# Will this change to a Trainium2 kernel pass its check?

The kernel runs 3 model parts in a row (dino, conformer, roberta) on the 8 cores of one Trainium2 chip. It is written with Tile and Bass and kept as a source tree under src/, which a build step joins into one file. The check builds it, runs it in the instruction-level simulator with the race detector on, and compares the outputs with a reference. The source before the change passes.

## The change

~~~diff
--- a/src/roberta/orders.py
+++ b/src/roberta/orders.py
@@ -15,8 +15,8 @@
     mix(A, 0), turn_top(B, 0), copy_top(B, 0), PV(A, 1), turn_mix(A, 0), copy_mix(A, 0, on=ACT),
     ST(B, 0), exps(B, 0), mix(A, 1), turn_mix(A, 1), copy_mix(A, 1), O(A, 0, 0), O(A, 0, 1),
     send_O(A, 0, on=ACT), O(A, 2, 0), O(A, 2, 1), send_O(A, 2, on=ACT), top(B, 1), turn_top(B, 1),
-    O(A, 3, 0), copy_top(B, 1), own_z(A, 0), own_z(A, 2), ST(B, 1), exps(B, 1), PV(B, 0), O(A, 3, 1), mix(B, 0), send_O(A, 3, on=ACT),
-    own_z(A, 3), turn_mix(B, 0), copy_mix(B, 0, on=ACT), PV(B, 1), mix(B, 1), add(A, 0), w(28), norm_columns, turn_mix(B, 1),
+    O(A, 3, 0), copy_top(B, 1), own_z(A, 0), own_z(A, 2), ST(B, 1), exps(B, 1), PV(B, 0),
+    O(A, 3, 1), mix(B, 0), send_O(A, 3, on=ACT), own_z(A, 3), turn_mix(B, 0), copy_mix(B, 0, on=ACT), PV(B, 1), mix(B, 1), add(A, 0), w(28), norm_columns, turn_mix(B, 1),
     copy_mix(B, 1, on=ACT), O(B, 1, 0), O(B, 1, 1), send_O(B, 1, on=ACT), add(A, 2), add(A, 3), root(A, on=ACT),
     O(B, 0, 0), O(B, 0, 1), send_O(B, 0, on=ACT), gelu_table, scale(A, 0), warm(2), turn(A, 0), scale(A, 1), turn(A, 1),
     read(A, 4, on=ACT), turn(A, 2), read(A, 0), read(A, 6), read(A, 1), read(A, 7), read(A, 2), read(A, 3),
@@ -38,9 +38,8 @@
         Q_out(B, 1, on=ACT), PV(A, 1), mix(A, 1), turn_mix(A, 0), copy_mix(A, 0, on=ACT), ST(B, 0), exps(B, 0),
         S(B, 1), turn_mix(A, 1), copy_mix(A, 1), O(A, 0, 0), O(A, 0, 1), send_O(A, 0, on=ACT),
         O(A, 2, 0), O(A, 2, 1), send_O(A, 2, on=ACT), top(B, 1), turn_top(B, 1), O(A, 3, 0),
-        copy_top(B, 1), own_z(A, 0), own_z(A, 2), ST(B, 1), exps(B, 1), PV(B, 0), O(A, 3, 1), mix(B, 0), send_O(A, 3, on=ACT), own_z(A, 3), add(A, 0),
-        turn_mix(B, 0), copy_mix(B, 0, on=ACT),
-        warm(1), PV(B, 1), mix(B, 1), warm(1), turn_mix(B, 1), copy_mix(B, 1, on=ACT), add(A, 2),
+        copy_top(B, 1), own_z(A, 0), own_z(A, 2), ST(B, 1), exps(B, 1), PV(B, 0), O(A, 3, 1), mix(B, 0),
+        send_O(A, 3, on=ACT), own_z(A, 3), add(A, 0), turn_mix(B, 0), copy_mix(B, 0, on=ACT), warm(1), PV(B, 1), mix(B, 1), warm(1), turn_mix(B, 1), copy_mix(B, 1, on=ACT), add(A, 2),
         add(A, 3), root(A, on=ACT), scale(A, 0), scale(A, 1), O(B, 1, 0), O(B, 1, 1), send_O(B, 1, on=ACT), gelu_table,
         O(B, 0, 0), O(B, 0, 1), turn(A, 0), turn(A, 1), turn(A, 2), read(A, 0), send_OR(B, 0), w(behind_B), read(A, 1),
         read(A, 6), read(A, 2), read(A, 7), read(A, 4, on=ACT), read(A, 5, on=ACT), read(A, 3), up1(A),
~~~

## Review

The diff re-wraps two lists of steps in src/roberta/orders.py; read name by name, both sides seem to hold the same steps in the same order. Do the lines of the file match the diff's old side, and is any text there sensitive to line breaks?

~~~text
$ cat -n src/roberta/orders.py | sed -n '1,75p'
1	from src.roberta.steps import (
2	    A, ACT, add, B, bias_columns, copy_mix, copy_top, exp_table, exps, f_add, f_read, f_residual, f_root, f_scale,
3	    f_turn, first_residual, gelu, gelu_table, K, K_out, mix, norm_columns, O, own, own_out, peer, peer_out, POOL,
4	    own_z, PV, Q, Q_out, read, root, S, scale, send_down, send_O, send_OR, ST, top, turn, turn_mix, turn_top, up1, up2,
5	    V, V_out, w, warm,
6	)
7	FIRST = (
8	    bias_columns, peer("w_k", 0), peer("w_q", 0), peer("w_k", 1), peer("w_q", 1), own_out("w_k"),
9	    own_out("w_q", on=ACT), w(10), exp_table, peer("w_k", 2), peer("w_k", 3), peer_out("w_k"), peer("w_q", 2),
10	    peer("w_q", 3), peer_out("w_q", on=ACT), own("w_v", 0), own("w_v", 1),
11	    S(A, 1), top(A, 1), S(A, 0), own("w_v", 2), own("w_v", 3), own_out("w_v", on=ACT), peer("w_v", 0),
12	    peer("w_v", 1), turn_top(A, 1), top(A, 0), turn_top(A, 0), copy_top(A, 0), S(B, 0), top(B, 0), ST(A, 0),
13	    exps(A, 0), copy_top(A, 1, on=ACT), peer("w_v", 2), peer("w_v", 3), peer_out("w_v", on=ACT), ST(A, 1),
14	    exps(A, 1), S(B, 1), PV(A, 0), first_residual(A), first_residual(B),
15	    mix(A, 0), turn_top(B, 0), copy_top(B, 0), PV(A, 1), turn_mix(A, 0), copy_mix(A, 0, on=ACT),
16	    ST(B, 0), exps(B, 0), mix(A, 1), turn_mix(A, 1), copy_mix(A, 1), O(A, 0, 0), O(A, 0, 1),
17	    send_O(A, 0, on=ACT), O(A, 2, 0), O(A, 2, 1), send_O(A, 2, on=ACT), top(B, 1), turn_top(B, 1),
18	    O(A, 3, 0), copy_top(B, 1), own_z(A, 0), own_z(A, 2), ST(B, 1), exps(B, 1), PV(B, 0), O(A, 3, 1), mix(B, 0), send_O(A, 3, on=ACT),
19	    own_z(A, 3), turn_mix(B, 0), copy_mix(B, 0, on=ACT), PV(B, 1), mix(B, 1), add(A, 0), w(28), norm_columns, turn_mix(B, 1),
20	    copy_mix(B, 1, on=ACT), O(B, 1, 0), O(B, 1, 1), send_O(B, 1, on=ACT), add(A, 2), add(A, 3), root(A, on=ACT),
21	    O(B, 0, 0), O(B, 0, 1), send_O(B, 0, on=ACT), gelu_table, scale(A, 0), warm(2), turn(A, 0), scale(A, 1), turn(A, 1),
22	    read(A, 4, on=ACT), turn(A, 2), read(A, 0), read(A, 6), read(A, 1), read(A, 7), read(A, 2), read(A, 3),
23	    up1(A), read(A, 5, on=ACT), up2(A, 0), up2(A, 1), up2(A, 2), gelu(A, 4), gelu(A, 5), gelu(A, 6), gelu(A, 0),
24	    gelu(A, 1), gelu(A, 7), up2(A, 3), gelu(A, 12), gelu(A, 8), gelu(A, 9), gelu(A, 2), gelu(A, 3), gelu(A, 13),
25	    gelu(A, 10), gelu(A, 14), gelu(A, 15), gelu(A, 11),
26	)
27	def attention(first, behind_B):
28	    return (
29	        send_down(B, 3), V(A, 0), Q(A, 2), w(first), Q(A, 0), K(A, 2), V(A, 1), K(A, 0), V(A, 2), Q(A, 1),
30	        K(A, 1), Q(A, 3), Q_out(A, 0, on=ACT), f_add(B, 0), f_add(B, 2), f_add(B, 3), f_root(B, on=ACT), f_scale(B, 0),
31	        f_turn(B, 0), f_scale(B, 1), V(A, 3), f_turn(B, 1), f_read(B, 4, on=ACT), K(A, 3), f_turn(B, 2),
32	        f_residual(B, on=POOL), f_read(B, 5, on=ACT), K_out(A, 1, on=ACT), f_read(B, 0), f_read(B, 1), V(B, 0),
33	        f_read(B, 2), f_read(B, 3), f_read(B, 6), f_read(B, 7), K(B, 2), K(B, 3), V_out(A), K(B, 0), K(B, 1),
34	        Q_out(A, 1), K_out(B, 1), V(B, 1), S(A, 1), K_out(A, 0, on=ACT), K_out(B, 0, on=ACT), top(A, 1), S(A, 0),
35	        top(A, 0), V(B, 2), Q(B, 0), Q(B, 1), Q_out(B, 0, on=ACT), V(B, 3), V_out(B, on=ACT),
36	        turn_top(A, 1), turn_top(A, 0), copy_top(A, 0), copy_top(A, 1, on=ACT), S(B, 0), top(B, 0), ST(A, 0),
37	        exps(A, 0), ST(A, 1), exps(A, 1), Q(B, 2), turn_top(B, 0), copy_top(B, 0), PV(A, 0), mix(A, 0), Q(B, 3),
38	        Q_out(B, 1, on=ACT), PV(A, 1), mix(A, 1), turn_mix(A, 0), copy_mix(A, 0, on=ACT), ST(B, 0), exps(B, 0),
39	        S(B, 1), turn_mix(A, 1), copy_mix(A, 1), O(A, 0, 0), O(A, 0, 1), send_O(A, 0, on=ACT),
40	        O(A, 2, 0), O(A, 2, 1), send_O(A, 2, on=ACT), top(B, 1), turn_top(B, 1), O(A, 3, 0),
41	        copy_top(B, 1), own_z(A, 0), own_z(A, 2), ST(B, 1), exps(B, 1), PV(B, 0), O(A, 3, 1), mix(B, 0), send_O(A, 3, on=ACT), own_z(A, 3), add(A, 0),
42	        turn_mix(B, 0), copy_mix(B, 0, on=ACT),
43	        warm(1), PV(B, 1), mix(B, 1), warm(1), turn_mix(B, 1), copy_mix(B, 1, on=ACT), add(A, 2),
44	        add(A, 3), root(A, on=ACT), scale(A, 0), scale(A, 1), O(B, 1, 0), O(B, 1, 1), send_O(B, 1, on=ACT), gelu_table,
45	        O(B, 0, 0), O(B, 0, 1), turn(A, 0), turn(A, 1), turn(A, 2), read(A, 0), send_OR(B, 0), w(behind_B), read(A, 1),
46	        read(A, 6), read(A, 2), read(A, 7), read(A, 4, on=ACT), read(A, 5, on=ACT), read(A, 3), up1(A),
47	        up2(A, 0), gelu(A, 0), gelu(A, 1), gelu(A, 2), gelu(A, 3), up2(A, 1), gelu(A, 4), up2(A, 2), gelu(A, 8),
48	        gelu(A, 9), gelu(A, 5), gelu(A, 10), up2(A, 3), gelu(A, 11), gelu(A, 6), gelu(A, 7), gelu(A, 12),
49	        gelu(A, 13), gelu(A, 14), gelu(A, 15),
50	    )
~~~

Lines 18-19 and 41-43 match the old side, and the re-wrapped tuples keep each name, argument and comma in place, so the step order is equal. Remaining hazard: code whose behaviour depends on line numbers or line length of orders.py. Does src/ use line numbers, frames, source text or hashes?

~~~text
$ grep -rnE 'lineno|inspect|_getframe|traceback|getsource|readlines|splitlines|read_text|open\(|hash|linecache|co_name|__code__' src
src/dino/plan.py:64:    k.exchange.open(FIRST_BLOCK, [k.h, k.gotA, k.gotB])
src/dino/plan.py:92:    k.exchange.open(SECOND_BLOCK + k.onward.sems, [k.h2all, k.parts_got, *k.onward.shared])
src/common/exchange.py:17:    def open(self, block, shared):
src/build.py:14:NAME = (SRC / "NAME").read_text().strip()
src/build.py:45:        self.name, self.text = name, path_of(name).read_text()
src/build.py:53:                sys.exit(f"{path_of(name)}:{n.lineno}: import src modules at the top of the file, by full path")
src/build.py:59:                            sys.exit(f"{path_of(name)}:{n.lineno}: write 'import {a.name} as x'")
src/build.py:64:                        self.names[a.asname or a.name] = (n.module, a.name, n.lineno)
src/build.py:85:        at = f"{path_of(self.name)}:{getattr(n, 'lineno', 0)}"
src/build.py:87:            assert isinstance(n.ctx, ast.Load) and n.lineno == n.end_lineno, f"{at}: not supported"
src/build.py:89:            self.edits.append((n.lineno, n.col_offset, n.end_col_offset, new))
src/build.py:95:                self.edit(n.lineno, n.col_offset, n.id, new)
src/build.py:103:                        self.edits.append((a.lineno, a.col_offset, a.end_col_offset, f"{a.name} as {self.prefix}{short}"))
src/build.py:105:                        self.edits.append((a.lineno, a.col_offset, a.end_col_offset, f"{a.name}, {short} as {self.prefix}{short}"))
src/build.py:108:            self.edits.append((n.lineno, n.col_offset, n.end_col_offset, "global " + ", ".join(self.prefix + x for x in n.names)))
src/build.py:111:            line = self.text.split("\n")[n.lineno - 1].encode()
src/build.py:112:            self.edit(n.lineno, line.index(n.name.encode(), line.index(b"class " if isinstance(n, ast.ClassDef) else b"def ", n.col_offset) + 4), n.name, self.prefix + n.name)
src/build.py:151:            lines[n.lineno - 1 : n.end_lineno] = [b""] * (n.end_lineno - n.lineno + 1)
src/roberta/plan.py:45:    k.exchange.open(BLOCK, [*k.recv, k.rows_out.image, image])
src/conformer/plan.py:54:    c.exchange.open(FIRST_BLOCK, [*recv, *c.part1.values(), image])
src/conformer/plan.py:61:    c.exchange.open(SECOND_BLOCK + c.onward.sems, shared)
~~~

The old and new step order in src/roberta/orders.py is equal, so a difference could come from code that keys on source lines. Does lib/concourse read line numbers or frames?

~~~text
$ grep -rnE 'lineno|_getframe|getsource|linecache|currentframe' lib/concourse
(library or docs, not printed)
~~~

The other side to open is who consumes these tuples. Where are FIRST and attention used?

~~~text
$ grep -rnE 'FIRST|attention|orders' src
src/dino/down.py:13:FIRST_STEPS = interleave(range(ONWARD_TILES), 4)
src/dino/down.py:80:    for m, part in FIRST_STEPS:
src/dino/config.py:30:V_FIRST = 3
src/dino/side_jobs.py:4:from src.dino.config import E, G, H, KT, NC, NT, TG, V_FIRST
src/dino/side_jobs.py:21:        self.v_job = {(t, h): 0 for t in range(V_FIRST) for h in range(H)}
src/dino/side_jobs.py:61:    for t in range(V_FIRST, NT):
src/dino/guard.py:91:def exact_attention(k):
src/dino/plan.py:10:STAGES = ("ln1", "attention", "oproj", "ln2", "gate_up", "down", "hand_over")
src/dino/plan.py:15:    "dino.att": Span(59392, 75104, "ln1", "attention"),
src/dino/plan.py:17:    "dino.exps": Span(134496, 12288, "attention", "attention"),
src/dino/plan.py:18:    "dino.exact": Span(146784, 16832, "attention", "attention"),
src/dino/plan.py:21:    "dino.x2": Span(163616, 6912, "attention", "gate_up"),
src/dino/plan.py:22:    "dino.exact_more": Span(170528, 5440, "attention", "attention"),
src/dino/plan.py:39:    "attention": {"score0": Banks(0, 2), "score1": Banks(2, 2), "acc": Banks(4, 3), "side": Banks(7)},
src/dino/plan.py:48:FIRST_BLOCK = Block(*(f"chunk{c}" for c in range(NC)), "mixA", "mixB", "sent")
src/dino/plan.py:57:def attention_tiles(k):
src/dino/plan.py:64:    k.exchange.open(FIRST_BLOCK, [k.h, k.gotA, k.gotB])
src/dino/plan.py:77:def fill_attention_tiles(k):
src/dino/attention.py:6:from src.dino.guard import exact_attention
src/dino/attention.py:62:def attention(k):
src/dino/attention.py:65:    exact_attention(k)
src/dino/attention.py:96:    with k.tc.tile_critical(name="attention", done=done):
src/dino/ln1.py:8:    BIAS_K01, BIAS_Q01, BIAS_QK2, BIAS_V01, BIAS_V2, CHUNKS, D, EPS, HD, KT, NC, T, V_FIRST, chunk_row,
src/dino/ln1.py:12:from src.dino.plan import attention_tiles, fill_attention_tiles, keep_tiles
src/dino/ln1.py:70:    attention_tiles(k)
src/dino/ln1.py:79:    fill_attention_tiles(k)
src/dino/ln1.py:167:    v = [EarlyV(k, t) for t in range(V_FIRST)]
src/dino/ln1.py:185:    for t in range(2, V_FIRST):
src/schedule.py:8:from src.conformer.attend import attention as conformer_attention
src/schedule.py:15:from src.dino.attention import attention as dino_attention
src/schedule.py:30:FIRST_BURST = 18
src/schedule.py:43:    enter("attention")
src/schedule.py:44:    dino_attention(d)
src/schedule.py:67:            conformer_attention(c)
src/schedule.py:83:    m.stream.burst(FIRST_BURST)
src/roberta/layers.py:5:from src.roberta.orders import FIRST, attention
src/roberta/layers.py:101:            steps(*FIRST)
src/roberta/layers.py:104:            steps(*attention(18, 10))
src/roberta/steps.py:2:from src.roberta.attention import Attention
src/roberta/orders.py:7:FIRST = (
(44 lines in all)
~~~

In src/, the lineno hits all lie in src/build.py, and src/roberta/layers.py lines 5, 101 and 104 use the tuples. Does build.py's per-line renaming keep working when names move to another or a longer line?

~~~text
$ cat -n src/build.py | sed -n '78,157p'
78	    def edit(self, line, col, old, new):
79	        if new != old:
80	            self.edits.append((line, col, old, new))
81	
82	    def visit(self, n, scopes, top):
83	        """scopes: the local names of the enclosing functions; top: whether n runs when the module is loaded."""
84	        local = lambda name: any(name in s for s in scopes)
85	        at = f"{path_of(self.name)}:{getattr(n, 'lineno', 0)}"
86	        if isinstance(n, ast.Attribute) and isinstance(n.value, ast.Name) and n.value.id in self.modules and not local(n.value.id):
87	            assert isinstance(n.ctx, ast.Load) and n.lineno == n.end_lineno, f"{at}: not supported"
88	            home, new = load(self.modules[n.value.id]).resolve(n.attr, at)
89	            self.edits.append((n.lineno, n.col_offset, n.end_col_offset, new))
90	            top and self.strong.add(home)
91	            return
92	        if isinstance(n, ast.Name):
93	            if not local(n.id) and (n.id in self.own or n.id in self.names):
94	                home, new = self.resolve(n.id, at)
95	                self.edit(n.lineno, n.col_offset, n.id, new)
96	                top and self.strong.add(home)
97	            return
98	        if isinstance(n, (ast.Import, ast.ImportFrom)):
99	            if not scopes and self.prefix:
100	                for a in n.names:
101	                    short = (a.asname or a.name).split(".")[0]
102	                    if a.asname or "." not in a.name:
103	                        self.edits.append((a.lineno, a.col_offset, a.end_col_offset, f"{a.name} as {self.prefix}{short}"))
104	                    else:
105	                        self.edits.append((a.lineno, a.col_offset, a.end_col_offset, f"{a.name}, {short} as {self.prefix}{short}"))
106	            return
107	        if isinstance(n, ast.Global):
108	            self.edits.append((n.lineno, n.col_offset, n.end_col_offset, "global " + ", ".join(self.prefix + x for x in n.names)))
109	            return
110	        if isinstance(n, (ast.FunctionDef, ast.AsyncFunctionDef, ast.ClassDef)) and not local(n.name) and n.name in self.own:
111	            line = self.text.split("\n")[n.lineno - 1].encode()
112	            self.edit(n.lineno, line.index(n.name.encode(), line.index(b"class " if isinstance(n, ast.ClassDef) else b"def ", n.col_offset) + 4), n.name, self.prefix + n.name)
113	        if isinstance(n, FUNCS):
114	            a = n.args
115	            args = [*a.posonlyargs, *a.args, *a.kwonlyargs, *filter(None, (a.vararg, a.kwarg))]
116	            outer = [*a.defaults, *filter(None, a.kw_defaults), *getattr(n, "decorator_list", ())]
117	            outer += [x for x in (*(y.annotation for y in args), getattr(n, "returns", None)) if x]
118	            for x in outer:
119	                self.visit(x, scopes, top)
120	            body = n.body if isinstance(n.body, list) else [n.body]
121	            mine = bound(body) | {x.arg for x in args}
122	            mine -= {g for x in ast.walk(n) if isinstance(x, ast.Global) for g in x.names}
123	            inner = [s for s in scopes if not isinstance(s, frozenset)] + [mine]
124	            for x in body:
125	                self.visit(x, inner, False)
126	        elif isinstance(n, ast.ClassDef):
127	            for x in (*n.bases, *n.keywords, *n.decorator_list):
128	                self.visit(x, scopes, top)
129	            for x in n.body:
130	                self.visit(x, [*scopes, frozenset(bound(n.body))], top)
131	        elif isinstance(n, COMPS):
132	            self.visit(n.generators[0].iter, scopes, top)
133	            mine = {x.id for g in n.generators for x in ast.walk(g.target) if isinstance(x, ast.Name)}
134	            inner = [s for s in scopes if not isinstance(s, frozenset)] + [mine]
135	            for x in ast.iter_child_nodes(n):
136	                if x is n.generators[0]:
137	                    for y in (x.target, *x.ifs):
138	                        self.visit(y, inner, top)
139	                else:
140	                    self.visit(x, inner, top)
141	        else:
142	            for x in ast.iter_child_nodes(n):
143	                self.visit(x, scopes, top)
144	
145	    def joined(self):
146	        lines = [x.encode() for x in self.text.rstrip("\n").split("\n")]
147	        for line, col, old, new in sorted(set(self.edits), reverse=True):
148	            end = old if isinstance(old, int) else col + len(old.encode())
149	            lines[line - 1] = lines[line - 1][:col] + new.encode() + lines[line - 1][end:]
150	        for n in self.drop:
151	            lines[n.lineno - 1 : n.end_lineno] = [b""] * (n.end_lineno - n.lineno + 1)
152	        return [x.decode() for x in lines]
153	
154	
155	LOADED = {}
156	
157
~~~

The grep placed the consumers of the tuples at src/roberta/layers.py lines 101 and 104. Does steps use anything besides the sequence of its arguments?

~~~text
$ cat -n src/roberta/layers.py | sed -n '55,125p'
55	    steps.ffn.up_pipeline(1, range(1, 15))
56	    steps.ffn.up(1, range(15, 16))
57	    k.table(INVERSE_ROOT)
58	    steps(
59	        down(B, 0, 0), down(B, 0, 1), down(B, 0, 2), down(B, 0, 3), send_down(B, 0), down(B, 4, 0), down(B, 4, 1),
60	        down(B, 4, 2), down(B, 4, 3), send_down(B, 4), f_add(B, 0), down(B, 5, 0), down(B, 5, 1), down(B, 5, 2),
61	        down(B, 5, 3), send_down(B, 5), f_add(B, 4), f_add(B, 5),
62	    )
63	    finish_half(k, steps.norm(1, 1), 1)
64	def gather(k, X, ch=0):
65	    cols = slice(0, D) if X == 0 else col(ch)
66	    def block(rank):
67	        text, h = divmod(rank, 2)
68	        first = T * text + P * X + 64 * h
69	        return slice(first, first + 64), cols
70	    mine = lambda rank: k.fin[X][64 * (rank % 2) : 64 * (rank % 2 + 1), cols]
71	    sem = (lambda rank: f"rows1{rank // 2}") if X else "rows0"
72	    k.rows_out.send(block, mine, sem=sem, sources=[k.fin[X][:, cols]], half=True, aside=True)
73	def finish_half(k, norm, X):
74	    nc, z, (gain, shift), small = k.nc, norm.z, k.params.rows[1, NL - 1], k.area("small")
75	    out = k.fin[X] = k.area("hidden").tile([P, D], BF16, name="res", bufs=3)
76	    a, b = col(0), col(1)
77	    first = lambda: scale_first(nc, out[:, a], z[:, a], norm.mean, gain[:, a])
78	    if X == 0:
79	        first()
80	        scale_last(nc, out[:, a], out[:, a], norm.rstd, shift[:, a])
81	        normalize(nc, out[:, b], z[:, b], norm.mean, norm.rstd)
82	    else:
83	        norm.moments()
84	        norm.rstd = rstd_by_act(nc, small, norm.var, k.consts.eps[EPS])
85	        first()
86	        minus = small.tile([P, 1], F32, name="minus_mean")
87	        nc.vector.scalar_tensor_tensor(minus[:], norm.mean, -1.0, norm.rstd, op0=ALU.mult, op1=ALU.mult)
88	        affine(nc, True, out[:, b], z[:, b], norm.rstd, minus[:])
89	        scale_last(nc, out[:, a], out[:, a], norm.rstd, shift[:, a])
90	        gather(k, X, 0)
91	    nc.vector.tensor_tensor(out=out[:, b], in0=out[:, b], in1=gain[:, b], op=ALU.mult)
92	    nc.vector.tensor_tensor(out=out[:, b], in0=out[:, b], in1=shift[:, b], op=ALU.add)
93	    gather(k, X, X)
94	def layers(k, before):
95	    start(k, before[-1])
96	    steps = None
97	    for layer in range(NL):
98	        k.arena.enter(f"layer_{layer}")
99	        steps = Steps(k, layer, steps)
100	        if layer == 0:
101	            steps(*FIRST)
102	        else:
103	            k.banks.order()
104	            steps(*attention(18, 10))
105	        if layer < NL - 1:
106	            _ffn(k, steps, layer)
107	        else:
108	            for rows_out in before:
109	                rows_out.store(behind=k.stream.sent[-1])
110	            _ffn_last(k, steps)
111	def store(k):
112	    out = k.rows_out
113	    half = lambda X, text: lambda t: t[T * text + P * X : T * text + P * (X + 1), :]
114	    out.arrived("rows0", out.image[:, :].rearrange("(t h p) d -> t h p d", t=PAIRS, h=2)[:, 0, :, :])
115	    out.store([lambda t, text=text: half(0, text)(t).rearrange("(j e) d -> e j d", e=8) for text in range(PAIRS)])
116	    for text in range(PAIRS):
117	        view = half(1, text)
118	        out.arrived(f"rows1{text}", view(out.image))
119	        out.store([view], on_act=text % 2 == 1)
~~~

The library grep pointed to lib/concourse/bass.py line 685, where a caller frame is taken through inspect. What is that frame used for?

~~~text
$ cat -n lib/concourse/bass.py | sed -n '670,715p'
(library or docs, not printed)
~~~

The library grep also listed debug file and line uses in lib/concourse/open_sends.py at 508 and 709. Does any code there or beside it compare or key on debug line data, beyond messages?

~~~text
$ grep -rnE '\.debug\b' lib/concourse
(library or docs, not printed)
~~~

Build.py edits each name at its own line and column from the right, so a moved name is renamed alike; the debug hits in lib/concourse include messages, notes, log lines, shapes and a table of source lines per instruction in compiler_utils.py. How does src/roberta/steps.py invoke the arguments of a Steps call?

~~~text
$ grep -rnE 'def __call__|\*steps|for step in|\(self, \*' src/roberta
src/roberta/start.py:21:    def make(self, *columns):
src/roberta/steps.py:70:    def __call__(self, *order):
~~~

The layers.py lines pass the tuples by star at 101 and 104 and pass no line data. What does the rest of src/build.py do with the joined lines: does it limit length or drop lines by position?

~~~text
$ cat -n src/build.py | sed -n '155,230p'
155	LOADED = {}
156	
157	
158	def load(name):
159	    if name not in LOADED:
160	        if not path_of(name).exists():
161	            sys.exit(f"no such module: {name}")
162	        LOADED[name] = Module(name)
163	        for m in LOADED[name].imports:
164	            load(m)
165	    return LOADED[name]
166	
167	
168	def main():
169	    load("src.main")
170	    for m in LOADED.values():
171	        for n in m.tree.body:
172	            if n not in m.drop:
173	                m.visit(n, [], True)
174	
175	    def needs(a, b, seen):  # whether loading a needs b loaded first
176	        seen.add(a)
177	        return any(x == b or (x not in seen and needs(x, b, seen)) for x in LOADED[a].strong - {a})
178	
179	    order, begun = [], set()
180	
181	    def place(name):
182	        begun.add(name)
183	        m = LOADED[name]
184	        for x in (*m.imports, *sorted(m.strong)):
185	            if x not in begun and (x in m.strong or not any(needs(x, y, set()) for y in begun - set(order))):
186	                place(x)
187	        order.append(name)
188	
189	    for name in ["src.main", *LOADED]:
190	        if name not in begun:
191	            place(name)
192	    out, where = ['"""Built by src/build.py from the modules under src/: edit those."""', "from __future__ import annotations"], []
193	    for name in order:
194	        out.append(f"# ---- {name}")
195	        where.append((len(out), name.replace(".", "/") + ".py"))
196	        out += LOADED[name].joined()
197	    target = Path(sys.argv[1]) if len(sys.argv) > 1 else SRC.parent / f"tile_{NAME}.py"
198	    text = "\n".join(out) + "\n"
199	    compile(text, str(target), "exec")
200	    target.write_text(text)
201	    Path("lines_" + target.name + ".json").write_text(json.dumps(where))
202	    print(f"{target.name}: {len(order)} modules, {len(out)} lines")
203	
204	
205	if __name__ == "__main__":
206	    main()
~~~

The order call is defined at src/roberta/steps.py line 70; build.py's main joins lines, compiles them and sets no length limit. Does the order call depend on anything but each item in sequence?

~~~text
$ cat -n src/roberta/steps.py | sed -n '1,80p'
1	from src.common.base import ACTF
2	from src.roberta.attention import Attention
3	from src.roberta.ffn import Ffn
4	from src.roberta.norm import Norm
5	from src.roberta.start import bias_columns as make_bias_columns
6	from src.roberta.start import first_residual as make_first_residual
7	from src.roberta.start import norm_columns as make_norm_columns
8	A, B = 0, 1
9	ACT, POOL = "ACT", "GpSimd"
10	def step(emit):
11	    return lambda *at, on=None: lambda s: emit(s, *at, on)
12	def both_norms(emit):
13	    return [step(lambda s, X, *at, site=site: emit(s.norm_of(site, X), *at)) for site in range(2)]
14	V = step(lambda s, X, i, on: s.att.v_mm(X, (2 * i, 2 * i + 1)))
15	K = step(lambda s, X, c, on: s.att.qk_mm("w_k", X, (c,)))
16	Q = step(lambda s, X, c, on: s.att.qk_mm("w_q", X, (c,)))
17	S = step(lambda s, X, g, on: s.att.scores(X, g))
18	turn_top = step(lambda s, X, g, on: s.att.max_T(X, g))
19	ST = step(lambda s, X, g, on: s.att.probs_mm(X, g))
20	PV = step(lambda s, X, g, on: s.att.values(X, g))
21	turn_mix = step(lambda s, X, g, on: s.att.mix_T(X, g))
22	O = step(lambda s, X, ch, g, on: s.att.o_mm(X, ch, g))
23	up1 = step(lambda s, X, on: s.ffn.up_first(X))
24	up2 = step(lambda s, X, b, on: s.ffn.up_second(X, b))
25	down = step(lambda s, X, ch, i, on: s.ffn.down_mm(X, ch, range(4 * i, 4 * i + 4)))
26	down_both = step(lambda s, X, i, on: s.ffn.down_both(X, range(4 * i, 4 * i + 4)))
27	own = step(lambda s, name, i, on: s.k.hand_over.own.piece(name, i))
28	peer = step(lambda s, name, i, on: s.k.hand_over.peer.piece(name, i))
29	exps = step(lambda s, X, g, on: s.att.probs_exp(X, g))
30	gelu = step(lambda s, X, c, on: s.ffn.gelu_four(X, *divmod(c, 4)))
31	top = step(lambda s, X, g, on: s.att.row_max(X, g))
32	mix = step(lambda s, X, g, on: s.att.divide(X, g))
33	first_residual = step(lambda s, X, on: make_first_residual(s.k, X))
34	send_OR = step(lambda s, X, ch, on: s.att.o_send_residual(X, ch))
35	send_down = step(lambda s, X, ch, on: s.ffn_side().ffn.down_send(X, ch))
36	own_out = step(lambda s, name, on: s.k.hand_over.own.store(s.att, name, on == ACT))
37	peer_out = step(lambda s, name, on: s.k.hand_over.peer.store(s.att, name, on == ACT))
38	V_out = step(lambda s, X, on: s.att.v_evac(X, on == ACT))
39	K_out = step(lambda s, X, g, on: s.att.qk_evac("w_k", X, g, on == ACT))
40	Q_out = step(lambda s, X, g, on: s.att.qk_evac("w_q", X, g, on == ACT))
41	copy_top = step(lambda s, X, g, on: s.att.max_T_evac(X, g, on == ACT))
42	copy_mix = step(lambda s, X, g, on: s.att.mix_T_evac(X, g, on == ACT))
43	send_O = step(lambda s, X, ch, on: s.att.o_send(X, ch, on == ACT))
44	own_z, _ = both_norms(lambda norm, ch, on: norm.begin(ch))
45	add, f_add = both_norms(lambda norm, ch, on: norm.add(ch))
46	root, f_root = both_norms(lambda norm, on: norm.aggregate(on))
47	scale, f_scale = both_norms(lambda norm, ch, on: norm.normalize(ch))
48	turn, f_turn = both_norms(lambda norm, part, on: norm.transpose(part))
49	read, f_read = both_norms(lambda norm, kk, on: norm.evacuate(kk, on == ACT))
50	residual, f_residual = both_norms(lambda norm, on: norm.residual(on == POOL))
51	w = lambda n: lambda s: s.k.stream.burst(n, s.k.pe.last)
52	warm = lambda n: lambda s: s.k.warm(n)
53	exp_table = lambda s: s.k.nc.scalar.preload_act_table_set("natural_log_exp_and_others")
54	gelu_table = lambda s: s.k.table(ACTF.Gelu_apprx_tanh)
55	bias_columns = lambda s: make_bias_columns(s.k)
56	norm_columns = lambda s: make_norm_columns(s.k)
57	class Steps:
58	    def __init__(self, k, layer, prev):
59	        self.k, self.layer, self.prev = k, layer, prev
60	        self.att, self.ffn = Attention(k, layer), Ffn(k, layer)
61	        self.norms = {}
62	    def norm(self, site, X):
63	        if (site, X) not in self.norms:
64	            self.norms[site, X] = Norm(self.k, site, self.layer, X)
65	        return self.norms[site, X]
66	    def norm_of(self, site, X):
67	        return (self.ffn_side() if site else self).norm(site, X)
68	    def ffn_side(self):
69	        return self if self.ffn.started or self.prev is None else self.prev
70	    def __call__(self, *order):
71	        for emit in order:
72	            emit(self)
~~~

Steps.__call__ (src/roberta/steps.py lines 70-72) runs each item in sequence and reads nothing of the source layout. The pass of the old source rests on the statement given with it. Does the check on the re-wrapped tuples pass?

## Verdict

1. The change alters two places of src/roberta/orders.py. In FIRST, old lines 18-19 are re-wrapped: O(A, 3, 0) to PV(B, 0), then O(A, 3, 1), mix(B, 0), send_O(A, 3, on=ACT), own_z(A, 3), turn_mix(B, 0), in the same sequence. In attention, old lines 41-43 become two lines, again with the same sequence from copy_top(B, 1) through add(A, 2). No argument, on=ACT or comma changes.
2. Memory, banks, semaphores and engine queues: layers.py lines 101 and 104 pass the tuples by star, and steps.py lines 70-72 call each item in order. The emitted sequence is therefore the same, with the same allocations, waits and increments. Shared bytes, lost waits, reachable counts and blocking orders are not opened.
3. Renaming in the build: build.py lines 92-97 record each name at its own line and column, and lines 146-149 apply edits from the right and bottom. Lines 192-200 join and compile without a length limit. Moved names are renamed alike.
4. Source positions: the lineno and debug matches in lib/concourse include messages, notes, shapes and a table of source lines in compiler_utils.py; bass.py lines 684-698 take frame variables for debugging. The Rust parts were not visible, so a dependence on line numbers there stays open, but is unlikely.
5. The risk that weighs most is that position dependence, and it likely comes out harmless. The unchanged source is stated to pass, so the changed kernel should pass too.

Forecast: passes.

## The check

~~~text
tile_stack_dino_conformer_roberta.py: 50 modules, 3619 lines
Relative error of output 0 in the simulator: 3.045e-03
Relative error of output 1 in the simulator: 4.780e-03
Relative error of output 2 in the simulator: 7.146e-03
1 passed
~~~

## What the pass rests on

The check passed with three outputs within tolerance, and the sequence of steps is what both versions share. Within the re-wrapped part, O(A, 3, 1) comes before send_O(A, 3). Where are the two methods behind them, and what state do they share?

~~~text
$ grep -rnE 'def |o_acc|o_ps|self\.o\b|self\.o\[|banks' src/roberta/attention.py
9:    def __init__(self, k, layer):
13:        self.ps, self.mT, self.pT, self.mix, self.mixT, self.o = ({} for _ in range(6))
14:    def v_mm(self, X, kks=range(KD)):
20:    def v_evac(self, X, on_act):
23:    def qk_mm(self, name, X, chunks=range(4)):
31:    def qk_evac(self, name, X, g, on_act):
42:        k.banks.release(ps)
43:    def scores(self, X, g):
51:    def row_max(self, X, g):
54:        self.k.banks.release(s)
55:    def max_T(self, X, g):
60:    def max_T_evac(self, X, g, on_act):
63:    def probs_mm(self, X, g):
76:    def probs_exp(self, X, g):
81:        k.banks.release(st)
82:    def values(self, X, g):
89:    def divide(self, X, g):
96:        k.banks.release(ps)
97:    def mix_T(self, X, g):
103:    def mix_T_evac(self, X, g, on_act):
108:        k.banks.release(ps)
109:    def _o_bank(self, X, ch):
112:    def o_mm(self, X, ch, g):
113:        if X not in self.o:
115:            self.o[X] = ColumnSums(self.k, COLS, lambda ch: self._o_bank(X, ch), mix, weight)
117:            self.o[X].mm(ch, kk, kk == KO - 1)
118:    def o_send_residual(self, X, ch):
119:        k, cols, ps = self.k, self.o[X].cols(ch), self.ps["o", X, ch]
123:        k.banks.release(ps)
125:    def o_send(self, X, ch, on_act=True):
127:        k.evacuate(k.u[0, X][:, self.o[X].cols(ch)], self.ps["o", X, ch], on_act)
~~~

The grep pointed to src/roberta/attention.py: o_mm at line 112 and o_send at line 125, sharing self.ps["o", X, ch]. What does the second half add to the bank, and what is done with the bank at the send?

~~~text
$ cat -n src/roberta/attention.py | sed -n '82,135p'
82	    def values(self, X, g):
83	        k = self.k
84	        ps = self.ps["pv", X, g] = k.bank([P, 4, VP])
85	        for i in range(4):
86	            pair, par = divmod(i, 2)
87	            probs, values = self.pT[X, g][:, par, pair], self.v[:, :, 4 * g + i, 0 : DH + 1]
88	            k.pe.sum(ps[:, i, 0 : DH + 1], lambda kc: probs[:, kc, :], lambda kc: values[:, kc, :], range(2))
89	    def divide(self, X, g):
90	        k, nc = self.k, self.k.nc
91	        ps = self.ps["pv", X, g]
92	        mix = self.mix[X, g] = k.area("small").tile([P, 256], BF16, name="mix", bufs=2)
93	        rec = k.area("small").tile([P, 4], F32, name="rec", bufs=2)
94	        nc.vector.reciprocal(rec[:], ps[:, :, DH])
95	        divide(nc, mix[:].rearrange("p (h e) -> p h e", h=4), ps[:, :, 0:DH], rec[:])
96	        k.banks.release(ps)
97	    def mix_T(self, X, g):
98	        k = self.k
99	        if X not in self.mixT:
100	            self.mixT[X] = k.area("small").tile([P, KO, P], BF16, name="mixT", bufs=2)
101	        ps = self.ps["xT", X, g] = k.bank([P, 2, P], BF16)
102	        k.pe.transpose_tiles(lambda j: ps[:, j, :], lambda j: self.mix[X, g][:, P * j : P * (j + 1)], range(2))
103	    def mix_T_evac(self, X, g, on_act):
104	        k, ps = self.k, self.ps["xT", X, g]
105	        for j in range(2):
106	            bias = k.params.bias("b_v", self.layer, 2 * g + j)
107	            affine(k.nc, on_act, self.mixT[X][:, 2 * g + j, :], ps[:, j, :], shift=bias)
108	        k.banks.release(ps)
109	    def _o_bank(self, X, ch):
110	        self.ps["o", X, ch] = self.k.bank([P, COLS[ch][1] - COLS[ch][0]])
111	        return self.ps["o", X, ch]
112	    def o_mm(self, X, ch, g):
113	        if X not in self.o:
114	            weight, mix = lambda kk: o(self.k, self.layer, kk), lambda kk: self.mixT[X][:, kk, :]
115	            self.o[X] = ColumnSums(self.k, COLS, lambda ch: self._o_bank(X, ch), mix, weight)
116	        for kk in (2 * g, 2 * g + 1):
117	            self.o[X].mm(ch, kk, kk == KO - 1)
118	    def o_send_residual(self, X, ch):
119	        k, cols, ps = self.k, self.o[X].cols(ch), self.ps["o", X, ch]
120	        k.nc.vector.scalar_tensor_tensor(
121	            out=k.u[0, X][:, cols], in0=k.res[0, X][:, cols], scalar=0.5, in1=ps[:], op0=ALU.mult, op1=ALU.add
122	        )
123	        k.banks.release(ps)
124	        send_sums(k, 0, X, ch, k.u[0, X])
125	    def o_send(self, X, ch, on_act=True):
126	        k = self.k
127	        k.evacuate(k.u[0, X][:, self.o[X].cols(ch)], self.ps["o", X, ch], on_act)
128	        send_sums(k, 0, X, ch, k.u[0, X])
~~~

The o_mm method takes its matmuls from ColumnSums, o_send copies through k.evacuate, and other methods release banks through k.banks; none of these is defined in that file. Where are ColumnSums and the bank release defined?

~~~text
$ grep -rnE 'class ColumnSums|def release|class .*Banks|def mm\(|def order\(' src
src/common/sums.py:2:class ColumnSums:
src/common/sums.py:13:    def mm(self, i, k, last=False):
src/common/arena.py:12:class Banks(NamedTuple):
src/common/arena.py:57:class FreeBanks:
src/common/arena.py:68:    def release(self, t):
src/common/arena.py:70:    def order(self):
src/common/pe.py:6:    def mm(self, out, lhsT, rhs, start, stop, **how):
~~~

ColumnSums is in src/common/sums.py and FreeBanks in src/common/arena.py; o_mm sends kk 2 and 3 for g equal to 1, and o_send reads the bank through k.evacuate. What does FreeBanks.release do to the tile?

~~~text
$ cat -n src/common/arena.py | sed -n '55,90p'
55	        self.arena.check_stage(self)
56	        return self.arena.sbuf.tile(shape, dtype, name=name, offset=self.at + byte, **how)
57	class FreeBanks:
58	    def __init__(self, pool, first):
59	        self.pool, self.free, self.held = pool, [(first + i) % N_BANKS for i in range(N_BANKS)], {}
60	    def take(self, shape, dtype=F32, n=1):
61	        starts = [b for b in self.free if n == 1 or (b % 2 == 0 and b + 1 in self.free)]
62	        first = min(starts, key=lambda b: max(self.free.index(b + i) for i in range(n)))
63	        for i in range(n):
64	            self.free.remove(first + i)
65	        t = bank_tile(self.pool, shape, dtype, f"b{first}", first, n)
66	        self.held[id(t)] = (t, range(first, first + n))
67	        return t
68	    def release(self, t):
69	        self.free.extend(self.held.pop(id(t))[1])
70	    def order(self):
71	        ((_, (held,)),) = self.held.values()
72	        self.free.sort(key=lambda b: (b // 2 != held // 2, b))
73	def bank_tile(pool, shape, dtype, name, first, width, **how):
74	    if size_of(shape, dtype) > width * BANK_BYTES or first + width > N_BANKS:
75	        raise ValueError(f"{name} does not fit into its PSUM banks")
76	    return pool.tile(shape, dtype, name=name, offset=first * BANK_BYTES, **how)
77	class Arena:
78	    def __init__(self, tc, stack, spans, banks, stages):
79	        self.stages = {s: i for i, s in enumerate(stages)}
80	        check_plan(spans, banks, self.stages)
81	        self.plan, self.bank_plan, self.areas, self.now = spans, banks, {}, stages[0]
82	        self.sbuf = stack.enter_context(tc.sbuf_pool(name="arena", bufs=1))
83	        self.psum = stack.enter_context(tc.psum_pool(name="banks", bufs=1))
84	    def enter(self, stage):
85	        assert self.stages[stage] == self.stages[self.now] + 1 or stage == self.now, f"{stage} after {self.now}"
86	        self.now = stage
87	    def check_stage(self, area):
88	        if not self.stages[area.first] <= self.stages[self.now] <= self.stages[area.last]:
89	            raise ValueError(f"area {area.name} is not in use in stage {self.now}")
90	    def area(self, name):
~~~

Does k.evacuate, as defined in src/, release the PSUM tile after its copy?

~~~text
$ grep -rnE 'def evacuate|banks.release|tile_release|\.release\(' src
src/roberta/norm.py:53:    def evacuate(self, kk, on_act):
src/roberta/norm.py:56:            self.k.banks.release(self.banks.pop(kk))
src/roberta/config.py:26:        self.banks.release(ps)
src/roberta/config.py:27:    def evacuate(self, out, ps, on_act, view=None):
src/roberta/config.py:29:        self.banks.release(ps)
src/roberta/start.py:27:            k.banks.release(ps)
src/roberta/hand_over.py:40:        k.banks.release(ps)
src/roberta/attention.py:42:        k.banks.release(ps)
src/roberta/attention.py:54:        self.k.banks.release(s)
src/roberta/attention.py:81:        k.banks.release(st)
src/roberta/attention.py:96:        k.banks.release(ps)
src/roberta/attention.py:108:        k.banks.release(ps)
src/roberta/attention.py:123:        k.banks.release(ps)
src/roberta/ffn.py:36:            k.banks.release(ps)
src/roberta/ffn.py:46:            k.banks.release(ps)
src/roberta/ffn.py:57:            k.banks.release(t)
src/roberta/ffn.py:76:        k.banks.release(ps)
~~~

FreeBanks.release pops the tile from the dict held and extends the list free, and src/roberta/config.py lines 27-29 show k.evacuate releasing the bank, so a later matmul may still use the tile. Does the kernel fail when send_O(A, 3) precedes O(A, 3, 1) in both re-wrapped tuples?

The change is safe because the step sequence is kept, above all O(A, 3, 1) before send_O(A, 3, on=ACT). The second half of o_mm adds kk 2 and 3 to the PSUM bank that o_send copies to k.u[0, A] and sends. With the send first, program order makes the copy take a sum without these two terms, and the late matmuls likely wait for that copy. No bank is taken between the two steps, so the bank is not another tile's. The norm should then work on incomplete sums in each layer.

~~~diff
--- a/src/roberta/orders.py
+++ b/src/roberta/orders.py
@@ -16,7 +16,7 @@
     ST(B, 0), exps(B, 0), mix(A, 1), turn_mix(A, 1), copy_mix(A, 1), O(A, 0, 0), O(A, 0, 1),
     send_O(A, 0, on=ACT), O(A, 2, 0), O(A, 2, 1), send_O(A, 2, on=ACT), top(B, 1), turn_top(B, 1),
     O(A, 3, 0), copy_top(B, 1), own_z(A, 0), own_z(A, 2), ST(B, 1), exps(B, 1), PV(B, 0),
-    O(A, 3, 1), mix(B, 0), send_O(A, 3, on=ACT), own_z(A, 3), turn_mix(B, 0), copy_mix(B, 0, on=ACT), PV(B, 1), mix(B, 1), add(A, 0), w(28), norm_columns, turn_mix(B, 1),
+    mix(B, 0), send_O(A, 3, on=ACT), O(A, 3, 1), own_z(A, 3), turn_mix(B, 0), copy_mix(B, 0, on=ACT), PV(B, 1), mix(B, 1), add(A, 0), w(28), norm_columns, turn_mix(B, 1),
     copy_mix(B, 1, on=ACT), O(B, 1, 0), O(B, 1, 1), send_O(B, 1, on=ACT), add(A, 2), add(A, 3), root(A, on=ACT),
     O(B, 0, 0), O(B, 0, 1), send_O(B, 0, on=ACT), gelu_table, scale(A, 0), warm(2), turn(A, 0), scale(A, 1), turn(A, 1),
     read(A, 4, on=ACT), turn(A, 2), read(A, 0), read(A, 6), read(A, 1), read(A, 7), read(A, 2), read(A, 3),
@@ -38,8 +38,8 @@
         Q_out(B, 1, on=ACT), PV(A, 1), mix(A, 1), turn_mix(A, 0), copy_mix(A, 0, on=ACT), ST(B, 0), exps(B, 0),
         S(B, 1), turn_mix(A, 1), copy_mix(A, 1), O(A, 0, 0), O(A, 0, 1), send_O(A, 0, on=ACT),
         O(A, 2, 0), O(A, 2, 1), send_O(A, 2, on=ACT), top(B, 1), turn_top(B, 1), O(A, 3, 0),
-        copy_top(B, 1), own_z(A, 0), own_z(A, 2), ST(B, 1), exps(B, 1), PV(B, 0), O(A, 3, 1), mix(B, 0),
-        send_O(A, 3, on=ACT), own_z(A, 3), add(A, 0), turn_mix(B, 0), copy_mix(B, 0, on=ACT), warm(1), PV(B, 1), mix(B, 1), warm(1), turn_mix(B, 1), copy_mix(B, 1, on=ACT), add(A, 2),
+        copy_top(B, 1), own_z(A, 0), own_z(A, 2), ST(B, 1), exps(B, 1), PV(B, 0), mix(B, 0),
+        send_O(A, 3, on=ACT), O(A, 3, 1), own_z(A, 3), add(A, 0), turn_mix(B, 0), copy_mix(B, 0, on=ACT), warm(1), PV(B, 1), mix(B, 1), warm(1), turn_mix(B, 1), copy_mix(B, 1, on=ACT), add(A, 2),
         add(A, 3), root(A, on=ACT), scale(A, 0), scale(A, 1), O(B, 1, 0), O(B, 1, 1), send_O(B, 1, on=ACT), gelu_table,
         O(B, 0, 0), O(B, 0, 1), turn(A, 0), turn(A, 1), turn(A, 2), read(A, 0), send_OR(B, 0), w(behind_B), read(A, 1),
         read(A, 6), read(A, 2), read(A, 7), read(A, 4, on=ACT), read(A, 5, on=ACT), read(A, 3), up1(A),
~~~

The build likely succeeds and no race should be reported; the roberta output should have wrong values, with a relative error far above the present 7.146e-03, while the other two outputs should keep their errors.

~~~text
tile_stack_dino_conformer_roberta.py: 50 modules, 3619 lines
E   concourse.bass_interp.WorkerFailure: Worker process crashed during simulation: 1 (exit code 1), 2 (exit code 1), 3 (exit code 1), 5 (exit code 1), 6 (exit code 1), 7 (exit code 1), 8 (exit code 1)
E   Worker 1 raised RuntimeError: Attempt to read from psum tensor b1_16448 but that data is in the middle of an accumulation group.
E   caused by RuntimeError: in instruction I-16485: OpDebugInfo(OpDebugInfoData { op_name: None, tensorizer_id: None, filename: Some("tile_stack_dino_conformer_roberta.py"), lineno: Some(583), bass_funcname: Some("common_evacuate__copy"), kernel_name: Some("test_tile_stack_dino_conformer_roberta:timed_kernel"), 
E   (The other workers' errors are in this exception's `raised`, and on stderr.)
1 failed
~~~

## Why

The change moves line breaks in FIRST and attention in src/roberta/orders.py and keeps every step in place; Steps.__call__ in src/roberta/steps.py calls the items in the order given. The changed kernel passed. That run does not isolate the order as the reason.

The try put O(A, 3, 1) behind send_O(A, 3, on=ACT) in both tuples. Its forecast slipped in letting the early copy go through and yield wrong values: worker 1 raised an error in common_evacuate__copy, at a read of PSUM tensor b1_16448, whose accumulation was still unfinished. Both tuples were edited; the read that stopped worker 1 comes from the edit in FIRST, which layer 0 runs before any layer runs attention.

In these runs the order with O(A, 3, 1) before send_O(A, 3, on=ACT) held, and the one with the send first failed.

Read before the verdict: src/roberta/orders.py:1-75, src/build.py:78-157, src/roberta/layers.py:55-125, lib/concourse/bass.py:670-715, src/build.py:155-230, src/roberta/steps.py:1-80.
